# Will this change to a Trainium2 kernel pass its check?

The kernel runs 3 model parts in a row (dcn, ernie, nllbd) on the 8 cores of one Trainium2 chip. It is written with Tile and Bass and kept as a source tree under src/, which a build step joins into one file. The check builds it, runs it in the instruction-level simulator with the race detector on, and compares the outputs with a reference. The source before the change passes.

## The change

~~~diff
--- /dev/null
+++ b/src/common/pipeline.py
@@ -0,0 +1,12 @@
+def run(kit, name: str, engine, fills, empty, tensors: list) -> None:
+    filled, emptied = (kit.tc.alloc_semaphore(f"{name}_{what}") for what in ("filled", "emptied"))
+    done: dict = {}
+    with kit.tc.tile_critical(name=name, done=done):
+        count = 0
+        for last in fills:
+            count += 1
+            last.then_inc(filled, 1)
+            engine.wait_ge(filled, count)
+            empty(count - 1).then_inc(emptied, 1)
+        done[(emptied, count)] = tensors
+
--- a/src/dcn/cross.py
+++ b/src/dcn/cross.py
@@ -1,25 +1,28 @@
+from src.common import pipeline
 from src.common.dims import ALU, P
-from src.dcn.pairs import crossed, product
+from src.dcn.pairs import banks, crossed, fills
 from src.dcn.plan import KO
 def run(kit, layer: int, ring) -> None:
     nc, weight = kit.nc, kit.sb(f"dcn.c{layer}.0")
     first, out = kit.sb("dcn.firstT"), kit.sb(f"dcn.x{layer + 1}T")
     prev = first if layer == 0 else kit.sb("dcn.x1T")
+    sources = [kit.sb("dcn.xT")] if layer == 0 else [prev, kit.sb("dcn.x1T.other")]
+    rhs = [source[:, :, k, :] for source in sources for k in range(2 * KO // len(sources))]
+    terms = [(lambda n, k=k: weight[:, k, n * P : (n + 1) * P], rhs[k]) for k in range(2 * KO)]
+    tiles = banks(ring, KO)
+    parts = [kit.sb("dcn.part", i) for i in range(len(tiles))]
+    def empty(i: int):
+        for j in range(2):
+            n, ps, part = 2 * i + j, tiles[i][:, j], parts[i][:, j]
+            nc.vector.scalar_tensor_tensor(out=part, in0=ps, scalar=kit.vec.col(f"dcn_b_c{layer}", n), in1=first[:, :, n, :], op0=ALU.add, op1=ALU.mult)
+            last = nc.vector.tensor_tensor(out=out[:, :, n, :], in0=part, in1=prev[:, :, n, :], op=ALU.add)
+        return last
+    touched = [weight, *sources, first, out, kit.sb("dcn.cols"), *tiles, *parts]
+    pipeline.run(kit, f"dcn_c{layer}", nc.vector, fills(kit, tiles, terms), empty, unique(touched))
     if layer == 0:
-        rhs = [kit.sb("dcn.xT")[:, :, k, :] for k in range(2 * KO)]
-    else:
-        rhs = [source[:, :, k, :] for source in (prev, kit.sb("dcn.x1T.other")) for k in range(KO)]
-    terms = [(lambda n, k=k: weight[:, k, n * P : (n + 1) * P], rhs[k]) for k in range(2 * KO)]
-    for i, ps in enumerate(product(kit, ring, KO, terms)):
-        part = kit.sb("dcn.part", i)
-        for j in range(2):
-            n = 2 * i + j
-            nc.vector.scalar_tensor_tensor(
-                out=part[:, j], in0=ps[:, j], scalar=kit.vec.col(f"dcn_b_c{layer}", n), in1=first[:, :, n, :], op0=ALU.add, op1=ALU.mult
-            )
-            nc.vector.tensor_tensor(out=out[:, :, n, :], in0=part[:, j], in1=prev[:, :, n, :], op=ALU.add)
-    if layer == 0:
-        kit.net.swap_pairs("dcn.x1T.other", crossed("dcn.x1T.other", out))
+        kit.net.swap_pairs("dcn.x1T.other", crossed(out))
     else:
         kit.net.swap_pairs("dcn.x2T.other", [(lambda landing: landing, out[:, 1])])
+def unique(tiles: list) -> list:
+    return list({tile.tensor.name: tile for tile in tiles}.values())
 
--- a/src/dcn/deep.py
+++ b/src/dcn/deep.py
@@ -1,27 +1,34 @@
+from src.common import pipeline
 from src.common.dims import ACT, F32, HALF, KD, P
 from src.common.mm import accumulate
 from src.dcn.config import WHO
-from src.dcn.pairs import crossed, product
+from src.dcn.pairs import banks, crossed, fills
 from src.dcn.plan import KH, KO
-def _relu(kit, tiles, first: int, out, bias: str) -> None:
-    for i, ps in enumerate(tiles):
+def _relu(kit, name: str, tiles: list, filling, out, bias: str, sources: list) -> None:
+    def empty(i: int):
         for j in range(2):
-            n = first + 2 * i + j
-            kit.nc.scalar.activation(out=out[:, :, n, :], in_=ps[:, j], func=ACT.Relu, bias=kit.vec.col(bias, n), scale=1.0)
+            n = 2 * i + j
+            last = kit.nc.scalar.activation(out=out[:, :, n, :], in_=tiles[i][:, j], func=ACT.Relu, bias=kit.vec.col(bias, n), scale=1.0)
+        return last
+    pipeline.run(kit, name, kit.nc.scalar, filling, empty, [*sources, out, kit.sb("dcn.cols"), *tiles])
 def first(kit, ring) -> None:
     xT, out = kit.sb("dcn.xT"), kit.sb("dcn.h1T")
-    for half in range(2):
-        w = kit.sb(f"dcn.d1.{half}")
-        for n0 in range(0, 4, 2):
-            terms = [(lambda n, k=k, n0=n0: w[:, k, (n0 + n) * P : (n0 + n + 1) * P], xT[:, :, k, :]) for k in range(KD)]
-            _relu(kit, product(kit, ring, 2, terms), 4 * half + n0, out, "dcn_b_d1")
-    kit.net.swap_pairs("dcn.h1T.other", crossed("dcn.h1T.other", out))
+    weights = [kit.sb(f"dcn.d1.{half}") for half in range(2)]
+    tiles = banks(ring, KH)
+    def filling():
+        for i, tile in enumerate(tiles):
+            w, n0 = weights[i // 2], 2 * (i % 2)
+            terms = [(lambda n, k=k: w[:, k, (n0 + n) * P : (n0 + n + 1) * P], xT[:, :, k, :]) for k in range(KD)]
+            yield from fills(kit, [tile], terms)
+    _relu(kit, "dcn_d1", tiles, filling(), out, "dcn_b_d1", [xT, *weights])
+    kit.net.swap_pairs("dcn.h1T.other", crossed(out))
 def second(kit, ring) -> None:
-    terms = []
-    for i, source in enumerate(("dcn.h1T", "dcn.h1T.other")):
-        w, hidden = kit.sb(f"dcn.d2.{i}"), kit.sb(source)
-        terms += [(lambda n, k=k, w=w: w[:, k, n * P : (n + 1) * P], hidden[:, :, k, :]) for k in range(KH)]
-    _relu(kit, product(kit, ring, KO, terms), 0, kit.sb("dcn.h2T"), "dcn_b_d2")
+    terms, hidden = [], [kit.sb("dcn.h1T"), kit.sb("dcn.h1T.other")]
+    weights = [kit.sb(f"dcn.d2.{i}") for i in range(2)]
+    for w, source in zip(weights, hidden):
+        terms += [(lambda n, k=k, w=w: w[:, k, n * P : (n + 1) * P], source[:, :, k, :]) for k in range(KH)]
+    tiles = banks(ring, KO)
+    _relu(kit, "dcn_d2", tiles, fills(kit, tiles, terms), kit.sb("dcn.h2T"), "dcn_b_d2", [*hidden, *weights])
 def last(kit, ring) -> list:
     nc, h2T, out = kit.nc, kit.sb("dcn.h2T"), kit.sb("dcn.sum.out")
     own = []
--- a/src/dcn/pairs.py
+++ b/src/dcn/pairs.py
@@ -1,11 +1,14 @@
 from src.common.dims import F32, P
 from src.dcn.config import TOKENS, WHO
-def product(kit, ring, n_tiles: int, terms: list) -> list:
-    tiles = [ring.next((P, 2, WHO, TOKENS), F32) for _ in range(n_tiles // 2)]
+def banks(ring, n_tiles: int) -> list:
+    return [ring.next((P, 2, WHO, TOKENS), F32) for _ in range(n_tiles // 2)]
+def fills(kit, tiles: list, terms: list):
     for t, (weight, rhs) in enumerate(terms):
-        for n in range(n_tiles):
-            kit.nc.tensor.matmul(tiles[n // 2][:, n % 2, :, :], lhsT=weight(n), rhs=rhs, start=t == 0 and n % 2 == 0, stop=t == len(terms) - 1 and n % 2 == 1)
-    return tiles
-def crossed(landing: str, src) -> list:
+        for n in range(2 * len(tiles)):
+            ends = t == len(terms) - 1 and n % 2 == 1
+            mm = kit.nc.tensor.matmul(tiles[n // 2][:, n % 2, :, :], lhsT=weight(n), rhs=rhs, start=t == 0 and n % 2 == 0, stop=ends)
+            if ends:
+                yield mm
+def crossed(src) -> list:
     return [(lambda out, to=1 - who: out[:, to], src[:, who]) for who in range(WHO)]
 
~~~

## Review

The change moves the loops of dcn/cross.py and those of first and second in dcn/deep.py into tile_critical sections with manual semaphores. Which lines of src/ mention tile_critical, alloc_semaphore, then_inc, wait_ge or done, and so show how existing critical sections are written?

~~~text
$ grep -rnE 'tile_critical|alloc_semaphore|then_inc|wait_ge|done\b' src
src/common/mm.py:8:    done, pairs = [], list(pairs)
src/common/mm.py:10:        done.append(nc.tensor.matmul(out, lhsT=lhsT, rhs=rhs, start=first and i == 0, stop=last and i == len(pairs) - 1))
src/common/mm.py:11:    return done[0]
src/common/kit.py:14:        self.clock, self.long_done = Clock(), False
src/common/kit.py:34:        self.long_done = True
src/common/arena.py:43:    done: list[tuple[int, int, tuple]] = []
src/common/arena.py:47:        busy = sorted((lo, hi) for lo, hi, other in done if not apart(mine, other))
src/common/arena.py:54:        done.append((start, start + slot.nbytes, mine))
src/common/arena.py:55:    return offsets, max(hi for _, hi, _ in done)
src/common/stream.py:14:        self.sems = [kit.tc.alloc_semaphore(f"stream{i}") for i in range(RING)]
src/common/stream.py:29:        with kit.tc.tile_critical(name=load.slot.replace(".", "_"), done={(sem, 16 * len(parts)): [tile]}):
src/common/stream.py:31:                kit.nc.sync.dma_start(out=out, in_=src).then_inc(sem, 16)
src/common/exchange.py:33:        return self.kit.long_done or start + self.landings[name].nbytes() / RATE < self.window_end
src/common/exchange.py:56:            assert name in self.arrival or not self.kit.long_done, f"{name} is never sent"
~~~

The grep showed one existing tile_critical, in src/common/stream.py line 29, with a done map from a semaphore and count to a tile list. Where in lib/concourse are tile_critical and its done argument defined and processed?

~~~text
$ grep -rnE 'tile_critical|critical|\bdone\b' lib/concourse
(library or docs, not printed)
~~~

The grep pointed to lib/concourse/tile_rust.pyi, lines 847 to 854, for tile_critical and done, and lines 823 to 829 for what loses effect in such a body. What does the stub promise about entry waits, exit waits, order inside the body and the meaning of done?

~~~text
$ cat -n lib/concourse/tile_rust.pyi | sed -n '820,895p'
(library or docs, not printed)
~~~

The stub lines 849 to 855 give only the signature of tile_critical; they show neither entry waits nor the meaning of done, so that question stays open. What do the documentation pages say of tile_critical, its entry wait, the done map and the dependencies inside?

~~~text
$ grep -rnE 'tile_critical|done=|critical section|wait_critical_data_deps' docs
(library or docs, not printed)
~~~

The grep pointed to docs/trainium-docs/programming-models/02-tile.md, lines 118 to 160, where Tile is said to put no waits between the body's instructions, same engine included. What exactly must the kernel order itself, and what does a done map add for entry, exit and left-out tensors?

~~~text
$ cat -n docs/trainium-docs/programming-models/02-tile.md | sed -n '114,166p'
(library or docs, not printed)
~~~

Line 153 showed that with done Tile has a body instruction wait for prior work on its tensors, and holds code after the section that needs a listed tile back until that tile's value is reached; by line 118 Tile puts no waits between the body's instructions. Hazards so far: the DVE write then read of dcn.part, the Activation and DVE completions behind one increment, left-out tiles, and PSUM ring reuse. What duties does the page leave to the kernel?

~~~text
$ cat -n docs/trainium-docs/programming-models/02-tile.md | sed -n '166,206p'
(library or docs, not printed)
~~~

Lines 168 to 180 showed that the kernel must order body instructions itself and list true values. Open hazards: dcn.part write then read on DVE, PSUM ring size, arena placement, dedup by tensor.name, and callers of the removed product or changed crossed. Where does src/ define or use ring, kit.sb, dcn.part, dcn.cols, product and crossed?

~~~text
$ grep -rnE 'class .*Ring|ring\.next|[Rr]ing\(|def (sb|col|next|tile|view|at)\(|alloc_sbuf|tile_pool|dcn\.part|dcn\.cols|crossed|product\(|import product|"dcn\.(x1T|x2T|h1T|firstT|h2T|xT)|^(KO|KH|KD|WHO|TOKENS)\b' src
src/ernie/config.py:5:TOKENS = 128 * BLOCKS
src/ernie/mlp.py:5:KH = HIDDEN // P
src/ernie/mlp.py:10:        ps = ring.next((P, 2, n), F32)
src/ernie/mlp.py:24:        ps = ring.next((P, per_bank, c.tokens), F32)
src/ernie/rope.py:15:            ps = ring.next((P, count, P), F32)
src/ernie/rope.py:25:        ps = ring.next((P, c.tokens), F32)
src/ernie/plan.py:8:KH = HIDDEN // P
src/ernie/leave.py:6:    ps = ring.next((P, KD, c.share), F32)
src/ernie/leave.py:12:    back = ring.next((c.share, KD, P), BF16)
src/ernie/enter.py:9:        ps = ring.next((P, 4, P), BF16)
src/ernie/qkv.py:11:        ps = ring.next((P, c.tokens), F32)
src/ernie/qkv.py:27:    back = ring.next((P, c.count, P), BF16)
src/ernie/oproj.py:9:    ps = ring.next((P, KD, c.share), F32)
src/ernie/oproj.py:16:    ps = ring.next((c.share, 1), F32)
src/nllbd/config.py:1:TOKENS = 96
src/nllbd/narrow.py:9:    hT, ps = kit.sb("nllbd.hT"), ring.next((P, TOKENS), F32)
src/nllbd/narrow.py:15:    hT, ps = kit.sb("nllbd.hT"), ring.next((TOKENS, P), F32)
src/nllbd/mlp.py:4:KH = HIDDEN // P
src/nllbd/mlp.py:13:    nc, hid, wd, ps = kit.nc, kit.sb("nllbd.hid.all"), kit.sb("nllbd.wd"), ring.next((TOKENS, P), F32)
src/nllbd/plan.py:11:KH = HIDDEN // P
src/nllbd/memory.py:7:        ps = ring.next((P, KD, P), BF16)
src/nllbd/memory.py:14:    ps = ring.next((P, MEMORY), F32)
src/nllbd/memory.py:18:    ps = ring.next((P, MEM_BLOCKS, P), F32)
src/nllbd/attend.py:9:    both = ring.next((TOKENS, HEADS, HALF), F32)
src/nllbd/attend.py:17:    back = ring.next((P, HEADS, len(sizes), TOKENS), BF16)
src/nllbd/attend.py:23:    mix = ring.next((P, TOKENS), F32)
src/nllbd/residual.py:9:        ps = ring.next((TOKENS, HALF), F32)
src/schedule.py:46:    dcn_enter.turned(kit, kit.ring(1, 4))
src/schedule.py:48:    kit.vec.turn("dcn.cols", kit.ring(1, 1))
src/schedule.py:50:    cross.run(kit, 0, kit.ring(0, 2))
src/schedule.py:52:    deep.first(kit, kit.ring(2, 4))
src/schedule.py:54:    cross.run(kit, 1, kit.ring(0, 2))
src/schedule.py:56:    deep.second(kit, kit.ring(2, 2))
src/schedule.py:58:    sums = deep.last(kit, kit.ring(4, 4))
src/schedule.py:60:    tail.cross(kit, kit.ring(0, 4))
src/schedule.py:66:    high, landed = kit.ring(6, 2), kit.net.landed
src/schedule.py:79:    yield from stage("ernie.norm", ernie_enter.run(kit, kit.ring(0, 4)))
src/schedule.py:80:    kit.vec.turn("ernie.cols", kit.ring(6, 1))
src/schedule.py:83:    rope.tables(kit, kit.ring(2, 2))
src/schedule.py:84:    kit.vec.turn("nllbd.turned", kit.ring(7, 1))
(97 lines in all)
~~~

The grep, cut at 40 of 97 lines, showed ring(0, 2), ring(2, 4), ring(0, 2) and ring(2, 2) in src/schedule.py lines 50 to 56, and left sb, dcn.part, crossed, product and alloc_sbuf undecided. How does src/common/kit.py place SBUF tensors and build rings over PSUM banks?

~~~text
$ cat -n src/common/kit.py | sed -n '1,75p'
1	from src.common.arena import Arena
2	from src.common.stream import Stream
3	from src.common.weave import Clock
4	SBUF_LIMIT = 207 * 1024
5	def whole(tensor):
6	    return tensor[tuple(slice(None) for _ in tensor.shape)]
7	class Kit:
8	    def __init__(self, tc, ins, outs, sbuf, psum, stages, slots, loads):
9	        self.tc, self.nc = tc, tc.nc
10	        self.ins = {name: whole(t) for name, t in ins.items()}
11	        self.outs = [whole(t) for t in outs]
12	        self.stages = {s.name for s in stages}
13	        self.entered: set[str] = set()
14	        self.clock, self.long_done = Clock(), False
15	        self.arena = Arena(sbuf, psum, slots, stages, SBUF_LIMIT)
16	        self.stream = Stream(self, loads)
17	        self.sb, self.ring = self.arena.sb, self.arena.ring
18	        self.windows: dict[str, float] = {}
19	        self.hooks: dict[str, list] = {}
20	        self.landed: list = []
21	        self.log: list[tuple[str, float]] = []
22	        self.rank = self.tc.nc.sync.partition_id()
23	        self.parity = self.rank % 2
24	        self.parity_dve = self.tc.nc.vector.partition_id() % 2
25	        self.fill = None
26	        self.net = None
27	        self.vec = None
28	    def enter(self, stage: str) -> None:
29	        assert stage in self.stages, stage
30	        self.entered.add(stage)
31	        self.log.append((stage, self.clock.now))
32	        self.stream.pump()
33	    def end_long(self) -> None:
34	        self.long_done = True
35	    def born(self, slot: str) -> bool:
36	        return self.arena.slots[slot].born in self.entered
37	    def event(self, name: str, inst=None) -> None:
38	        self.stream.event(name, inst)
39	        if name in self.windows:
40	            self.landed.append((name, inst))
41	    def open_windows(self) -> None:
42	        while self.landed:
43	            name, inst = self.landed.pop(0)
44	            self.net.window(self.windows[name], inst)
45	            for send in self.hooks.get(name, []):
46	                send()
~~~

Lines 15 to 17 of src/common/kit.py showed that sb and ring belong to Arena, which is given the slots and the stages; line 14 creates the clock. How does src/common/arena.py name and share tensors, assign PSUM banks, and treat two slots that share bytes?

~~~text
$ cat -n src/common/arena.py | sed -n '1,80p'
1	from dataclasses import dataclass
2	from src.common.dims import BANK, BANKS, P, size_of
3	ALIGN = 32
4	MARGIN = 12.0
5	FAR = 15.0
6	@dataclass(frozen=True)
7	class Stage:
8	    name: str
9	    start: float
10	    end: float
11	    fills: bool = False
12	@dataclass(frozen=True)
13	class Slot:
14	    name: str
15	    shape: tuple
16	    dtype: object
17	    born: str
18	    dies: str
19	    copies: int = 1
20	    @property
21	    def stride(self) -> int:
22	        n = size_of(self.dtype)
23	        for d in self.shape[1:]:
24	            n *= d
25	        return -(-n // ALIGN) * ALIGN
26	    @property
27	    def nbytes(self) -> int:
28	        return self.stride * self.copies
29	def place(slots: list[Slot], stages: list[Stage]) -> tuple[dict[str, int], int]:
30	    at = {s.name: (i, s) for i, s in enumerate(stages)}
31	    life = {}
32	    for s in slots:
33	        (a, born), (b, dies) = at[s.born], at[s.dies]
34	        assert s.name not in life and born.start <= dies.end, s.name
35	        life[s.name] = (a, born, b, dies)
36	    def before(x, y) -> bool:
37	        (_, _, end, dies), (start, born, _, _) = x, y
38	        if dies.fills == born.fills:
39	            return end < start and dies.end + MARGIN <= born.start
40	        return dies.end + FAR <= born.start
41	    def apart(x, y) -> bool:
42	        return before(x, y) or before(y, x)
43	    done: list[tuple[int, int, tuple]] = []
44	    offsets = {}
45	    for slot in sorted(slots, key=lambda s: (-s.nbytes, life[s.name][0], life[s.name][2])):
46	        mine = life[slot.name]
47	        busy = sorted((lo, hi) for lo, hi, other in done if not apart(mine, other))
48	        start = 0
49	        for lo, hi in busy:
50	            if start + slot.nbytes <= lo:
51	                break
52	            start = max(start, hi)
53	        offsets[slot.name] = start
54	        done.append((start, start + slot.nbytes, mine))
55	    return offsets, max(hi for _, hi, _ in done)
56	class Ring:
57	    def __init__(self, arena: "Arena", first: int, count: int):
58	        assert first + count <= BANKS
59	        self.arena, self.first, self.count, self.turn = arena, first, count, 0
60	    def next(self, shape, dtype, name: str = "ps"):
61	        nbytes = size_of(dtype)
62	        for d in shape[1:]:
63	            nbytes *= d
64	        wide = -(-nbytes // BANK)
65	        if self.turn % self.count + wide > self.count:
66	            self.turn = 0
67	        bank = self.first + self.turn % self.count
68	        self.turn = (self.turn + wide) % self.count
69	        return self.arena.bank(bank, shape, dtype, name)
70	class Arena:
71	    def __init__(self, sbuf, psum, slots: list[Slot], stages: list[Stage], limit: int):
72	        self.sbuf, self.psum = sbuf, psum
73	        self.slots = {s.name: s for s in slots}
74	        self.offsets, self.total = place(slots, stages)
75	        assert self.total <= limit, f"the plan takes {self.total} bytes of a partition, {limit} are there"
76	        self.tiles: dict[tuple[str, int], object] = {}
77	    def sb(self, name: str, copy: int = 0):
78	        slot = self.slots[name]
79	        copy %= slot.copies
80	        if (name, copy) not in self.tiles:
~~~

Lines 57 to 69 of src/common/arena.py showed a bank taken by turn from a fixed range, and lines 77 to 80 a cached SBUF tile per name and copy modulo copies; place, lines 29 to 55, lets slots share bytes when their stages lie apart; the naming lies below line 80. Which lines name the tensors, size dcn.part, KO and KH, and call product or crossed?

~~~text
$ grep -rnE 'dcn\.part|dcn\.cols|^K[OHD]\b|WHO = |WHO,|alloc_(sbuf|psum)|self\.(sbuf|psum)\b|tile_pool|def (bank|col|swap_pairs)\b|product\(kit|import.*product|crossed\(|name=f|return self\.tiles|TOKENS = ' src
src/ernie/config.py:5:TOKENS = 128 * BLOCKS
src/ernie/mlp.py:5:KH = HIDDEN // P
src/ernie/plan.py:8:KH = HIDDEN // P
src/nllbd/config.py:1:TOKENS = 96
src/nllbd/mlp.py:4:KH = HIDDEN // P
src/nllbd/plan.py:11:KH = HIDDEN // P
src/schedule.py:48:    kit.vec.turn("dcn.cols", kit.ring(1, 1))
src/dcn/cross.py:2:from src.dcn.pairs import crossed, product
src/dcn/cross.py:13:    for i, ps in enumerate(product(kit, ring, KO, terms)):
src/dcn/cross.py:14:        part = kit.sb("dcn.part", i)
src/dcn/cross.py:22:        kit.net.swap_pairs("dcn.x1T.other", crossed("dcn.x1T.other", out))
src/dcn/config.py:1:TOKENS = 128
src/dcn/config.py:6:WHO = 2
src/dcn/plan.py:7:KO, KH = OWN // P, HIDDEN // P
src/dcn/plan.py:9:    Group("dcn.cols", {"dcn_b_c0": OWN, "dcn_b_d1": HIDDEN, "dcn_b_c1": OWN, "dcn_b_d2": OWN}, "dcn.in", "dcn.in", "dcn.d2"),
src/dcn/plan.py:25:        Slot("dcn.xT", (P, WHO, KD, TOKENS), BF16, "dcn.in", "dcn.d1"),
src/dcn/plan.py:26:        Slot("dcn.firstT", (P, WHO, KO, TOKENS), BF16, "dcn.in", "dcn.c1"),
src/dcn/plan.py:27:        Slot("dcn.x1T", (P, WHO, KO, TOKENS), BF16, "dcn.c0", "dcn.c1"),
src/dcn/plan.py:28:        Slot("dcn.x2T", (P, WHO, KO, TOKENS), BF16, "dcn.c1", "dcn.c2"),
src/dcn/plan.py:29:        Slot("dcn.part", (P, 2, WHO, TOKENS), F32, "dcn.c0", "dcn.c1", copies=2),
src/dcn/plan.py:30:        Slot("dcn.h1T", (P, WHO, KH, TOKENS), BF16, "dcn.d1", "dcn.d2"),
src/dcn/plan.py:31:        Slot("dcn.h2T", (P, WHO, KO, TOKENS), BF16, "dcn.d2", "dcn.d3"),
src/dcn/plan.py:42:        Slot("dcn.x1T.other", (P, WHO, KO, TOKENS), BF16, born, "dcn.c1"),
src/dcn/plan.py:43:        Slot("dcn.h1T.other", (P, WHO, KH, TOKENS), BF16, born, "dcn.d2"),
src/dcn/pairs.py:3:def product(kit, ring, n_tiles: int, terms: list) -> list:
src/dcn/pairs.py:4:    tiles = [ring.next((P, 2, WHO, TOKENS), F32) for _ in range(n_tiles // 2)]
src/dcn/pairs.py:9:def crossed(landing: str, src) -> list:
src/dcn/deep.py:4:from src.dcn.pairs import crossed, product
src/dcn/deep.py:17:            _relu(kit, product(kit, ring, 2, terms), 4 * half + n0, out, "dcn_b_d1")
src/dcn/deep.py:18:    kit.net.swap_pairs("dcn.h1T.other", crossed("dcn.h1T.other", out))
src/dcn/deep.py:24:    _relu(kit, product(kit, ring, KO, terms), 0, kit.sb("dcn.h2T"), "dcn_b_d2")
src/common/arena.py:72:        self.sbuf, self.psum = sbuf, psum
src/common/arena.py:82:            tile = self.sbuf.tile(list(slot.shape), slot.dtype, offset=offset, name=f"{name.replace('.', '_')}_{copy}")
src/common/arena.py:84:        return self.tiles[name, copy]
src/common/arena.py:85:    def bank(self, bank: int, shape, dtype, name: str):
src/common/arena.py:87:        return self.psum.tile(list(shape), dtype, offset=bank * BANK, name=name)
src/common/dims.py:6:KD = D // P
src/common/vectors.py:46:    def col(self, name: str, k: int):
src/common/exchange.py:60:    def swap_pairs(self, name: str, pieces: list) -> None:
~~~

The grep showed dcn.part with copies=2 at src/dcn/plan.py line 29, and crossed or product called in cross.py and deep.py only among listed lines. An open hazard is the DVE write then read of dcn.part inside the section without a wait. What do the docs say of back-to-back dependent instructions on one engine?

~~~text
$ grep -rnE '[Ss]ame[- ]engine|same engine|back-to-back|[Pp]ipelin(ed|e) (write|hazard|drain)|read[- ]after[- ]write|RAW\b|within one engine|own (earlier )?writes|on one engine' docs/trainium-docs
(library or docs, not printed)
~~~

The grep pointed to docs/trainium-docs/engines/02-vector-engine.md line 325, on DVE reads after writes, and to programming-models/01-bass.md line 203, on same-engine waits. Does the text around line 325 cover a full-width SBUF tile written by one DVE instruction and read by the next without a semaphore?

~~~text
$ cat -n docs/trainium-docs/engines/02-vector-engine.md | sed -n '312,360p'
(library or docs, not printed)
~~~

Line 325 of 02-vector-engine.md came close: for trn2 in the default relaxed ordering mode, where one DVE instruction directly follows another and no semaphore separates them, it reports stale reads of the tail of a tile just written and of a tensor_reduce result used as a per-partition scalar operand; it names a semaphore, an intervening DVE instruction or strict ordering as remedies, and has raw Bass write the semaphore by hand. In the changed cross.py empty(), scalar_tensor_tensor writes part and tensor_tensor reads it with no wait. Open: the tile naming in dedup and the lines of vectors.py and exchange.py. Does the check report this race?

## Verdict

1. The change puts the matmuls of dcn/cross.py and of first and second in dcn/deep.py, with the DVE or Activation work on them, into tile_critical sections with done; the only explicit waits are on filled.
2. Before, this was ordinary Tile code, and 02-vector-engine.md line 325 says Tile emits a semaphore for data dependencies within one engine too.
3. Now 02-tile.md lines 118 and 169 leave order inside the body to the kernel.
4. PE to consumer: the last matmul of each bank increments filled, and the engine waits for its count; this rests on PE completing in order, which was not read.
5. Banks: arena.py lines 64 to 68 advance a ring by the banks that a tile needs; schedule.py lines 50 to 56 give 2, 4, 2 and 2 banks. The values of KO and KH were not printed, so distinct banks are likely, as is distinct storage of two dcn.part copies (plan.py line 29).
6. Edges: done lists tiles at emptied; whether tensor.name differs between PSUM tiles, and the tile behind vec.col, were not read. By 02-tile.md line 160 Tile warns and keeps the drains where the context writes a tensor that done does not list, so this weighs little.
7. Deadlock across sections and swaps was not fully followed; it stays open but is less likely.
8. Weightiest: in cross.py empty(), scalar_tensor_tensor writes part and the next DVE instruction, tensor_tensor, reads the same bytes. No wait, semaphore or drain stands between them. Line 325 does not count the pipeline flush between DVE instructions as protection for such a read. The race detector likely reports it: a data race.

Forecast: data race.

## The check

~~~text
tile_stack_dcn_ernie_nllbd.py: 41 modules, 1525 lines
E   concourse.bass_interp.WorkerRaceCondition: Worker process crashed during simulation: 1 (exit code 1), 2 (exit code 1), 3 (exit code 1), 4 (exit code 1), 5 (exit code 1), 6 (exit code 1), 7 (exit code 1), 8 (exit code 1)
E   Worker 1 raised bass_rust.RaceCondition: Single-core race (core 0)
E   READ(dcn_part_0_310) without proper synchronization with prior op WRITE(dcn_part_0_310) which is DVE instruction #6, but this READ is only synchronized with DVE instructions through #5.
E   Prior Instruction I-345 : DVE TensorScalarPtr wait:S[DVE_88]>=5 out=[dt.float32@dcn_part_0_310_set:[[512, 128], [1, 256]]] in=[dt.float32@ps_308_set:[[512, 128], [1, 256]], dt.float32@dcn_cols_0_305_set:[[20, 128], [1, 1]], dt.bfloat16@dcn_firstT_0_293_set:[[1024, 128], [512, 2], [1, 128]]] op0=AluOpType.add reverse0=False op1=AluOpType.mult reverse1=False apply_transpose=False is_tensor_scalar_addr=False is_scalar_tensor_tensor=True is_tensor_tensor_scan=False negate_second_output=False  layer=timed_kernel
E   Current Instruction I-346 : DVE TensorTensor out=[dt.bfloat16@dcn_x1T_0_307_set:[[1024, 128], [512, 2], [1, 128]]] in=[dt.float32@dcn_part_0_310_set:[[512, 128], [1, 256]], dt.bfloat16@dcn_firstT_0_293_set:[[1024, 128], [512, 2], [1, 128]]] op=AluOpType.add  layer=timed_kernel
E   Prior WRITE AP: PhysicalAccessPattern(ap=[[512, 128], [1, 256]], offset=0, dtype=dt.float32, dynamic_ap_info=None, memref='dcn_part_0_310', memsetref='dcn_part_0_310_set', shape_register=None, bass_ap=None)
E   Current READ AP: PhysicalAccessPattern(ap=[[512, 128], [1, 256]], offset=0, dtype=dt.float32, dynamic_ap_info=None, memref='dcn_part_0_310', memsetref='dcn_part_0_310_set', shape_register=None, bass_ap=None)
E   Shadow view of prior WRITE:131
E   Shadow view of current READ:131
E   Prior Instruction Traceback:
E     File "test_sim_stack_dcn_ernie_nllbd.py", line 1161, in test_tile_stack_dcn_ernie_nllbd
E       _rtest()
E     File "test_sim_stack_dcn_ernie_nllbd.py", line 867, in test_tile_stack_dcn_ernie_nllbd
E       _ret = tile_stack_dcn_ernie_nllbd_kernel(tc, ins, outs)
E     File "src/main.py:18, in tile_stack_dcn_ernie_nllbd_kernel
E       schedule__run(tc, ins, outs)
E     File "src/schedule.py:29, in schedule__run
E       schedule__dcn(kit)
E     File "src/schedule.py:50, in schedule__dcn
E       dcn_cross__run(kit, 0, kit.ring(0, 2))
E     File "src/dcn/cross.py:21, in dcn_cross__run
E       common_pipeline__run(kit, f"dcn_c{layer}", nc.vector, dcn_pairs__fills(kit, tiles, terms), empty, dcn_cross__unique(touched))
E     File "src/common/pipeline.py:10, in common_pipeline__run
E       empty(count - 1).then_inc(emptied, 1)
E     File "src/dcn/cross.py:17, in empty
E       nc.vector.scalar_tensor_tensor(out=part, in0=ps, scalar=kit.vec.col(f"dcn_b_c{layer}", n), in1=first[:, :, n, :], op0=common_dims__ALU.add, op1=common_dims__ALU.mult)
E   Current Instruction Traceback:
E     File "test_sim_stack_dcn_ernie_nllbd.py", line 1161, in test_tile_stack_dcn_ernie_nllbd
E       _rtest()
E     File "test_sim_stack_dcn_ernie_nllbd.py", line 867, in test_tile_stack_dcn_ernie_nllbd
E       _ret = tile_stack_dcn_ernie_nllbd_kernel(tc, ins, outs)
E     File "src/main.py:18, in tile_stack_dcn_ernie_nllbd_kernel
E       schedule__run(tc, ins, outs)
E     File "src/schedule.py:29, in schedule__run
E       schedule__dcn(kit)
E     File "src/schedule.py:50, in schedule__dcn
E       dcn_cross__run(kit, 0, kit.ring(0, 2))
E     File "src/dcn/cross.py:21, in dcn_cross__run
E       common_pipeline__run(kit, f"dcn_c{layer}", nc.vector, dcn_pairs__fills(kit, tiles, terms), empty, dcn_cross__unique(touched))
E     File "src/common/pipeline.py:10, in common_pipeline__run
...
E     File "src/dcn/cross.py:18, in empty
E       last = nc.vector.tensor_tensor(out=out[:, :, n, :], in0=part, in1=prev[:, :, n, :], op=common_dims__ALU.add)
E   caused by RuntimeError: in instruction I-346: OpDebugInfo(OpDebugInfoData { op_name: None, tensorizer_id: None, filename: Some("tile_stack_dcn_ernie_nllbd.py"), lineno: Some(855), bass_funcname: Some("dcn_cross__run.<locals>.empty"), kernel_name: Some("test_tile_stack_dcn_ernie_nllbd:timed_kernel"), 
E   (The other workers' errors are in this exception's `raised`, and on stderr.)
1 failed
~~~

## Finding the cause

The check answered yes: RaceCondition on dcn_part_0_310 between I-345 and I-346 from src/dcn/cross.py lines 17 and 18. Does check.log name any further race, warning or drain beside this one?

~~~text
$ grep -rnE 'raised |READ\(|WRITE\(|[Ww]arning|drain|Prior Instruction I-|Current Instruction I-' check.log
575:E   Worker 1 raised bass_rust.RaceCondition: Single-core race (core 0)
576:E   READ(dcn_part_0_310) without proper synchronization with prior op WRITE(dcn_part_0_310) which is DVE instruction #6, but this READ is only synchronized with DVE instructions through #5.
578:E   Prior Instruction I-345 : DVE TensorScalarPtr wait:S[DVE_88]>=5 out=[dt.float32@dcn_part_0_310_set:[[512, 128], [1, 256]]] in=[dt.float32@ps_308_set:[[512, 128], [1, 256]], dt.float32@dcn_cols_0_305_set:[[20, 128], [1, 1]], dt.bfloat16@dcn_firstT_0_293_set:[[1024, 128], [512, 2], [1, 128]]] op0=AluOpType.add re
579:E   Current Instruction I-346 : DVE TensorTensor out=[dt.bfloat16@dcn_x1T_0_307_set:[[1024, 128], [512, 2], [1, 128]]] in=[dt.float32@dcn_part_0_310_set:[[512, 128], [1, 256]], dt.bfloat16@dcn_firstT_0_293_set:[[1024, 128], [512, 2], [1, 128]]] op=AluOpType.add  layer=timed_kernel
~~~

The failing pair lies at src/dcn/cross.py lines 17 and 18, as the message shows. How do the changed lines of src/dcn/cross.py now read, so that a wait can be set between the write and the read of part?

~~~text
$ cat -n src/dcn/cross.py | sed -n '1,30p'
1	from src.common import pipeline
2	from src.common.dims import ALU, P
3	from src.dcn.pairs import banks, crossed, fills
4	from src.dcn.plan import KO
5	def run(kit, layer: int, ring) -> None:
6	    nc, weight = kit.nc, kit.sb(f"dcn.c{layer}.0")
7	    first, out = kit.sb("dcn.firstT"), kit.sb(f"dcn.x{layer + 1}T")
8	    prev = first if layer == 0 else kit.sb("dcn.x1T")
9	    sources = [kit.sb("dcn.xT")] if layer == 0 else [prev, kit.sb("dcn.x1T.other")]
10	    rhs = [source[:, :, k, :] for source in sources for k in range(2 * KO // len(sources))]
11	    terms = [(lambda n, k=k: weight[:, k, n * P : (n + 1) * P], rhs[k]) for k in range(2 * KO)]
12	    tiles = banks(ring, KO)
13	    parts = [kit.sb("dcn.part", i) for i in range(len(tiles))]
14	    def empty(i: int):
15	        for j in range(2):
16	            n, ps, part = 2 * i + j, tiles[i][:, j], parts[i][:, j]
17	            nc.vector.scalar_tensor_tensor(out=part, in0=ps, scalar=kit.vec.col(f"dcn_b_c{layer}", n), in1=first[:, :, n, :], op0=ALU.add, op1=ALU.mult)
18	            last = nc.vector.tensor_tensor(out=out[:, :, n, :], in0=part, in1=prev[:, :, n, :], op=ALU.add)
19	        return last
20	    touched = [weight, *sources, first, out, kit.sb("dcn.cols"), *tiles, *parts]
21	    pipeline.run(kit, f"dcn_c{layer}", nc.vector, fills(kit, tiles, terms), empty, unique(touched))
22	    if layer == 0:
23	        kit.net.swap_pairs("dcn.x1T.other", crossed(out))
24	    else:
25	        kit.net.swap_pairs("dcn.x2T.other", [(lambda landing: landing, out[:, 1])])
26	def unique(tiles: list) -> list:
27	    return list({tile.tensor.name: tile for tile in tiles}.values())
~~~

The printed lines hold one error, that of worker 1, on the pair I-345 and I-346 and dcn_part_0_310, and no drain warning; src/dcn/cross.py lines 17 and 18 carry no wait. Does a counted semaphore between the two DVE instructions let the kernel pass?

The detector names a READ of dcn_part_0_310 by I-346, the tensor_tensor at src/dcn/cross.py line 18, after the WRITE by I-345, the scalar_tensor_tensor at line 17. The write is DVE instruction 6, but the read is synchronized only through 5. Both run inside the tile_critical body opened by src/common/pipeline.py, where, by 02-tile.md line 118, Tile puts no waits between the body's instructions, same engine included. Before the change both were ordinary Tile code. The waits on filled come before the pair, not between its two instructions. A semaphore of the kernel's own can be incremented by the first instruction and awaited before the second. Tile i and element j give n = 2 * i + j, so the count to await is n + 1.

~~~diff
--- a/src/dcn/cross.py
+++ b/src/dcn/cross.py
@@ -11,10 +11,13 @@
     terms = [(lambda n, k=k: weight[:, k, n * P : (n + 1) * P], rhs[k]) for k in range(2 * KO)]
     tiles = banks(ring, KO)
     parts = [kit.sb("dcn.part", i) for i in range(len(tiles))]
+    scaled = kit.tc.alloc_semaphore(f"dcn_c{layer}_scaled")
     def empty(i: int):
         for j in range(2):
             n, ps, part = 2 * i + j, tiles[i][:, j], parts[i][:, j]
-            nc.vector.scalar_tensor_tensor(out=part, in0=ps, scalar=kit.vec.col(f"dcn_b_c{layer}", n), in1=first[:, :, n, :], op0=ALU.add, op1=ALU.mult)
+            product = nc.vector.scalar_tensor_tensor(out=part, in0=ps, scalar=kit.vec.col(f"dcn_b_c{layer}", n), in1=first[:, :, n, :], op0=ALU.add, op1=ALU.mult)
+            product.then_inc(scaled, 1)
+            nc.vector.wait_ge(scaled, n + 1)
             last = nc.vector.tensor_tensor(out=out[:, :, n, :], in0=part, in1=prev[:, :, n, :], op=ALU.add)
         return last
     touched = [weight, *sources, first, out, kit.sb("dcn.cols"), *tiles, *parts]
~~~

The race on dcn_part_0_310 should go away, because each tensor_tensor now waits for the count n + 1 that its own scalar_tensor_tensor raises. The kernel likely passes; a second fault in the Activation sections or at the swaps, hidden behind this race, is possible but less likely.

~~~text
tile_stack_dcn_ernie_nllbd.py: 41 modules, 1528 lines
Relative error of output 0 in the simulator: 3.303e-03
Relative error of output 1 in the simulator: 4.630e-03
Relative error of output 2 in the simulator: 5.721e-03
1 passed
~~~

The fix was run again with one part left out at a time (lines of the changed kernel):
- src/dcn/cross.py:14: needed; without it: E   NameError: name 'scaled' is not defined
- src/dcn/cross.py:17: needed; without it: E   concourse.bass_interp.WorkerRaceCondition: Worker process crashed during simulation: 1 (exit code 1), 2 (exit code 1), 3 (exit code 1), 4 (exit code 1), 5 (exit code 1), 6 (exit code 1), 7 (exit c

## Why

In src/dcn/cross.py the change moves scalar_tensor_tensor, which writes dcn.part, and tensor_tensor, which reads it, into the tile_critical body opened in src/common/pipeline.py. By 02-tile.md line 118, Tile puts no waits between instructions of such a body, even on one engine. Both run on DVE, and the wait on filled comes before the pair. The first run ended in RaceCondition: I-346 read dcn_part_0_310 synchronized only through DVE instruction 5, while its write, I-345, was instruction 6. With the semaphore scaled incremented by the write and awaited before the read, the kernel passed; without the edit at line 17, WorkerRaceCondition came back.

In these runs, the DVE write and read of dcn.part failed inside the tile_critical body with no wait between them, and held as ordinary Tile code and, inside the body, with a counted semaphore between them.

Read before the verdict: lib/concourse/tile_rust.pyi:820-895, docs/trainium-docs/programming-models/02-tile.md:114-166, docs/trainium-docs/programming-models/02-tile.md:166-206, src/common/kit.py:1-75, src/common/arena.py:1-80, docs/trainium-docs/engines/02-vector-engine.md:312-360.
